# Will this change to a Trainium2 kernel pass its check?

The kernel runs 3 model parts in a row (pythia, phi, minicpm) on the 8 cores of one Trainium2 chip. It is written with Tile and Bass and kept as a source tree under src/, which a build step joins into one file. The check builds it, runs it in the instruction-level simulator with the race detector on, and compares the outputs with a reference. The source before the change passes.

## The change

~~~diff
--- a/src/common/exchange.py
+++ b/src/common/exchange.py
@@ -22,7 +22,7 @@
         self.cc = self.collective.__enter__()
         self.slots = list(self.cc.sems)
         self.sent = self.slots.pop() if counted else None
-        self.triggers, self.sources, self.told, self.own, self.settled = [], [], 0, 0, 0
+        self.triggers, self.sources, self.told, self.own, self.settled, self.last_engines = [], [], 0, 0, 0, 0
     def close(self):
         assert not self.slots, "flows of the block that nothing uses"
         for view in self.sources:
@@ -79,6 +79,7 @@
     def all_to_root(self, flow, pieces, arrived):
         self.sources += [here for _, here in pieces(0)]
         engines = sum(mask.bit_count() for mask in ROOT_ENGINES)
+        self.last_engines = engines
         for arm in arms(self.tc, ENG.Pool):
             root = arm.chip[0]
             transfers = [
@@ -90,17 +91,16 @@
             ]
             self.cc.remote_dma_fused(transfers, local_sem=self.sent)
             if arm.rank == 0:
-                self.cc.wait_inc(flow.slot, CORES * engines, acquire=[arrived])
-            self._settle(arm, engines)
+                self.cc.wait_inc(flow.slot, CORES * engines, acquire=arrived)
     def settle(self):
         if self.told:
             for arm in arms(self.tc, ENG.Pool):
-                self._settle(arm)
+                self._settle(arm, self.last_engines)
         else:
-            self._settle(None)
+            self._settle(None, self.last_engines)
         for view in self.sources:
             self.arena.check_view(view)
-        self.settled, self.sources, self.told, self.own = len(self.triggers), [], 0, 0
+        self.settled, self.sources, self.told, self.own, self.last_engines = len(self.triggers), [], 0, 0, 0
     def _settle(self, arm, more=0):
         broadcasts = len(self.triggers) - self.settled
         count = broadcasts * self.nc.gpsimd.remote_dma_broadcast_local_sem_inc + more
--- a/src/common/packing.py
+++ b/src/common/packing.py
@@ -5,7 +5,7 @@
 WAYS = (
     (600, 5), (300, 5), (600, 3), (1024, 3), (300, 8), (600, 4), (1536, 4), (1024, 4), (600, 2), (2048, 4), (1536, 2)
 )
-FOUND = (600, 4, 0)
+FOUND = (600, 4, 1)
 SEEDS, ROUNDS, HEAT = 3, 1500, 500
 ORDERS = (
     lambda t: (-t[2], t[1], -t[0]),
--- a/src/main.py
+++ b/src/main.py
@@ -24,9 +24,9 @@
     "minicpm.score phi.settled",
     "minicpm.more",
     "minicpm.context phi.last minicpm.context phi.last",
-    "minicpm.mix phi.out0 phi.last",
+    "minicpm.mix phi.out0 phi.out0 phi.last",
     "minicpm.x2 phi.last minicpm.x2",
-    "minicpm.ffn phi.leave phi.out0 minicpm.ffn phi.stores phi.out1 phi.out1 minicpm.ffn phi.stores minicpm.ffn phi.end",
+    "minicpm.ffn phi.leave minicpm.ffn phi.stores phi.out1 phi.out1 minicpm.ffn phi.stores minicpm.ffn phi.end",
 )
 def input_shard_spec():
     return shards_of(LAYERS)
--- a/src/minicpm/config.py
+++ b/src/minicpm/config.py
@@ -16,7 +16,8 @@
 FL = 800
 KT_F = 6
 REM = 32
-NB = 80
+GW = 640
+HW = GW // 2
 EPS = 1e-6
 SCALE = 0.102062073
 WINDOW = 32
@@ -34,5 +35,8 @@
     columns=("w_q", "w_kv", "w_o", "w_gate", "w_up"), rows=("w_down",),
     lat_past=(EVERY, None, None), rot_past=(EVERY, None, None), w_uk=(None, EVERY, None),
 )
-FLOWS = 6
+QUERIES = slice(0, HL * ROW)
+LATENT = slice(HL * ROW, HL * ROW + KV)
+MIXED = slice(1536, 1536 + GW)
+FLOWS = 5
 
--- a/src/minicpm/constants.py
+++ b/src/minicpm/constants.py
@@ -1,3 +1,4 @@
+from concourse import bass
 from src.common.base import ALU, CORES
 from src.common.constants import selection
 from src.minicpm.config import B, BL, C, H, KV, QW, ROT, ROW_COS, ROW_END, ROW_GC, ROW_SIN
@@ -42,4 +43,7 @@
     dve.tensor_copy(k.idp[:], k.ident[:].rearrange("p (s m) -> p s m", s=2)[:, :, 0:H])
 def late_constants(k):
     selection(k, k.s4[:], k.ident[:].rearrange("p (g b) -> p b g", g=4))
+def own_slot(k):
+    k.pool.memset(k.own[:], 0.0)
+    k.copy("p", k.own[:, bass.ds(k.xch.rank(k.pool), 1), :], k.s4[:].unsqueeze(1))
 
--- a/src/minicpm/ffn.py
+++ b/src/minicpm/ffn.py
@@ -1,9 +1,7 @@
 from src.common.base import ACT, ALU, D, KD, P
-from src.common.exchange import all_to_all
 from src.common.norm import inverse_rms, sum_over
 from src.common.pe import GROUPS
-from src.common.reduce import pe_sum
-from src.minicpm.config import B, DOWN, EPS, GATE_UP, KT_F, NB, NL, REM
+from src.minicpm.config import B, DOWN, EPS, GATE_UP, GW, HW, KT_F, REM
 COLUMNS = ((0, 192), (192, 192), (384, 192), (576, 224))
 def _gate_up_bank(k, rows=slice(0, P)):
     return k.whole("gate_up")[rows, 0:448].rearrange("p (j n) -> p j n", j=2)
@@ -49,38 +47,40 @@
     for g, (rows, bank) in enumerate(zip(GROUPS, banks)):
         k.copy_words("va"[g % 2], k.hidt[rows].rearrange("p t b -> p (t b)"), bank[rows, 0 : KT_F * B])
     k.copy_words("a", k.hidr[:], banks[3][0:REM, rest])
+def down_bank(k, half):
+    return k.whole("down", half)[:, 0:HW]
 def residual(k):
+    for half in range(2):
+        for g, rows in enumerate(GROUPS):
+            k.mm(down_bank(k, half)[rows, :], k.own[:, 2 * g + half, :], k.part[:], start=True)
+def down(k):
+    def tile_(hid, w, half, groups=range(4)):
+        for g in groups:
+            at = GW * (g - groups[0]) + HW * half
+            k.mm(down_bank(k, half)[GROUPS[g], :], hid, w[:, at : at + HW])
+    for hid, w in ((k.hidr[:], k.wdr[:]), *((k.hidt[:, t, :], DOWN.of(k.wd, t)) for t in (0, 1, 4, 2, 3))):
+        for half in range(2):
+            tile_(hid, w, half)
+    for half, letter in enumerate("va"):
+        for n, groups in enumerate((range(2), range(2, 4))):
+            tile_(k.hidt[:, KT_F - 1, :], k.wdl[n][:], half, groups)
+        k.copy(letter, k.psend[:, HW * half : HW * half + HW], down_bank(k, half))
+def send_shares(k):
+    def pieces(rank):
+        there = k.shares[rank // 4][GROUPS[rank % 4], :]
+        return [(there[:, GW * g : GW * g + GW], k.psend[rows, :]) for g, rows in enumerate(GROUPS)]
+    k.xch.all_to_root(k.xch.flow(), pieces, k.shares)
+def sum_shares(k):
+    for half, letter in enumerate("va"):
+        acc = k.whole("out", half)[:, 0:HW]
+        for n, shares in enumerate(k.shares):
+            for g, rows in enumerate(GROUPS):
+                at = GW * g + HW * half
+                k.xch.reader(k.mm(acc[rows, :], k.s4[:], shares[:, at : at + HW], start=n == 0))
+        k.copy(letter, k.fin[:, HW * half : HW * half + HW], acc)
+def store_out(k):
     for g, rows in enumerate(GROUPS):
-        k.mm(k.whole("out")[rows, 0:NB], k.s4[:], k.part[:, NB * g : NB * g + NB], start=True)
-def down(k):
-    parts = [(k.whole("down", n), *cores) for n, cores in enumerate(((0, 4), (4, 2), (6, 2)))]
-    def tile_(hid, w, parts, first_core=0, start=False):
-        w = w.rearrange("p (s n) -> p s n", n=NL)
-        for bank, s, n in parts:
-            s -= first_core
-            for g, rows in enumerate(GROUPS):
-                k.mm(bank[rows, 0 : n * NB], hid, w[:, s : s + n, NB * g : NB * g + NB], start=start)
-    tile_(k.hidr[:], k.wdr[:], parts, start=True)
-    for t in (0, 1, 4, 2, 3):
-        tile_(k.hidt[:, t, :], DOWN.of(k.wd, t), parts)
-    last = k.hidt[:, KT_F - 1, :]
-    tile_(last, k.wdl[0][:], parts[:1])
-    tile_(last, k.wdl[1][:], parts[1:], first_core=4)
-    for letter, (bank, s, n) in zip("vav", parts):
-        k.copy(letter, k.psend[:, s : s + n].rearrange("p s n -> p (s n)"), bank[:, 0 : n * NB])
-def send_shares(k):
-    all_to_all(k, k.precv[:], k.psend[:], "R p S f -> S p R f")
-def sum_shares(k):
-    pe_sum(k, k.whole("out")[:, 0:NB], k.precv[:])
-    k.copy("a", k.fin[:], k.whole("out")[:, 0:NB])
-def send_out(k):
-    columns = lambda rank, g: slice(NL * rank + NB * g, NL * rank + NB * g + NB)
-    pieces = lambda rank: [(k.rows_of_out[:, columns(rank, g)], k.fin[rows, :]) for g, rows in enumerate(GROUPS)]
-    k.xch.all_to_root(k.xch.flow(), pieces, k.rows_of_out)
-def store_out(k):
-    for half, queue in enumerate((k.sp, k.act)):
-        columns = slice(D // 2 * half, D // 2 * half + D // 2)
-        k.xch.store(queue, k.out[:, columns], k.rows_of_out[:, columns])
+        k.xch.store((k.sp, k.act)[g % 2], k.out[:, GW * g : GW * g + GW], k.fin[rows, :])
 def ffn(k):
     square_x2(k)
     k.x2_is_here, *_ = apply_g_m(k)
@@ -98,8 +98,8 @@
     yield
     k.wait("shares")
     sum_shares(k)
-    send_out(k)
+    store_out(k)
     yield
-    store_out(k)
+    k.xch.settle()
     k.xch.close()
 
--- a/src/minicpm/front.py
+++ b/src/minicpm/front.py
@@ -59,7 +59,7 @@
     for h, (bank, _) in enumerate(where):
         k.copy("va"[bank], dst[:, h, 0:C], outs[h])
 def _to_sequences(k, there, here):
-    all_to_all(k, there[:], here[:], "R (S i) f -> S (R i) f", i=BL)
+    all_to_all(k, there, here[:], "R (S i) f -> S (R i) f", i=BL)
 def send_new_latent(k):
     _to_sequences(k, k.kvrecv, k.kvsend)
 def send_queries(k):
--- a/src/minicpm/layer.py
+++ b/src/minicpm/layer.py
@@ -1,8 +1,8 @@
-from src.common.base import BANK, BF16, D, P
+from src.common.base import BANK, BF16, P
 from src.common.layer import Layer
 from src.minicpm import config, plan
 from src.minicpm.attention import context_stage, more, score
-from src.minicpm.config import B
+from src.minicpm.config import B, LATENT, MIXED, QUERIES
 from src.minicpm.ffn import ffn
 from src.minicpm.front import absorb, ask, keys, prepare, turn_x
 from src.minicpm.loads import cache as cache_loads, gate_up, query_weights, rope_keys_of_all, vectors, w_o, w_q, w_uv
@@ -14,6 +14,7 @@
 def cache(k):
     k.stream.run("minicpm_cache", cache_loads(k, 0, 1))
 def more_cache(k):
+    k.pool.memset(k.inbox[:], 0.0)
     k.stream.run("minicpm_more_cache", [*rope_keys_of_all(k), *cache_loads(k, 2)], k.xch.last_send)
 def early(k):
     k.stream.run("minicpm_early", [w_uv(k), w_o(k)])
@@ -32,9 +33,11 @@
     def start(self):
         self.banks = [self.bank("whole", [P, BANK], at=n) for n in range(8)]
         self.banks16 = [b[:].bitcast(BF16) for b in self.banks]
-    def receives(self):
-        self.rows_of_out = self.nc.dram_tensor("minicpm_rows", [B, D], BF16)[:, :]
-        return [t[:] for t in (self.qrecv, self.kvrecv, self.mrecv, self.x2t, self.precv)] + [self.rows_of_out]
+    def receives(self, other):
+        self.shares = [other, self.inbox[:]]
+        self.qrecv, self.kvrecv = (self.inbox[0:B, cols] for cols in (QUERIES, LATENT))
+        self.mrecv = self.inbox[:, MIXED]
+        return [self.inbox[:], self.x2t[:]]
     def whole(self, purpose, at=None):
         return self.banks[self.bank_number(purpose, at)][:]
     def whole16(self, purpose, at=None):
--- a/src/minicpm/mix.py
+++ b/src/minicpm/mix.py
@@ -2,6 +2,7 @@
 from src.common.exchange import all_gather
 from src.common.pe import GROUPS
 from src.minicpm.config import B, HE, HL, NL
+from src.minicpm.constants import own_slot
 from src.minicpm.ffn import clear_gate_slots, load_silu_table, residual
 from src.minicpm.loads import last, late
 def apply_w_uv(k):
@@ -19,7 +20,7 @@
     k.copy("a", k.mixrow[:, NL + 3 * HE :], k.whole("heads", 2)[:, 0 : 2 * HE])
     k.copy("v", k.mixrow[:, NL : NL + 3 * HE], k.whole("heads", 1)[:, 0 : 3 * HE])
 def send_mix(k):
-    all_gather(k, k.mrecv[:], [(k.mrecv[:], k.mixrow[0::8, :])], "R p f -> S (R p) f")
+    all_gather(k, k.mrecv, [(k.mrecv, k.mixrow[0::8, :])], "R p f -> S (R p) f")
 def transpose_mix(k):
     dst = k.mixt[:].bitcast(F32).rearrange("p c j (r i) -> p c j r i", r=CORES)
     for c in range(5):
@@ -52,6 +53,7 @@
     flat = lambda ap: ap.rearrange("p t b -> p (t b)")
     all_gather(k, flat(k.x2t[:]), [(flat(k.x2t[:]), flat(k.x2s[0::2]))], "R p f -> S (R p) f")
 def mix(k):
+    own_slot(k)
     apply_w_uv(k)
     send_mix(k)
     k.stream.run("minicpm_late", late(k), k.xch.triggers[-1])
--- a/src/minicpm/plan.py
+++ b/src/minicpm/plan.py
@@ -1,7 +1,7 @@
 from src.common.arena import held
 from src.common.base import CORES, D, F32, KD, P
 from src.minicpm.config import (
-    B, BL, C, DOWN, FL, GATE_UP, GATE_UP_IN, H, HE, HL, HQ, KT_F, KV, NB, NL, Q, QW, REM, ROT, ROW, ROW_END, ST,
+    B, BL, C, DOWN, FL, GATE_UP, GATE_UP_IN, GW, H, HE, HL, HQ, KT_F, KV, NL, Q, QW, REM, ROT, ROW, ROW_END, ST,
     WINDOW,
 )
 TILES = {
@@ -45,8 +45,6 @@
     "qt": held([HQ, HL * B], "ask absorb"),
     "qsend": held([B, HL * ROW], "absorb more"),
     "kvsend": held([B, KV], "ask more"),
-    "qrecv": held([B, HL * ROW], "more_cache score"),
-    "kvrecv": held([B, KV], "more_cache keys"),
     "nrow": held([B, KV], "keys", F32),
     "nturn": held([B, ROT], "keys", F32),
     "dexp": held([B, CORES, KV], "keys score"),
@@ -73,7 +71,7 @@
     **{f"dg{i}": held([P, 2, H], "context") for i in range(2)},
     "ctxt": held([P, 2, BL, H], "context mix"),
     "mixrow": held([P, 640], "mix ffn"),
-    "mrecv": held([P, 640], "more_cache x2"),
+    "inbox": held([P, D], "more_cache ffn"),
     "mixt": held([P, 5, 4, B], "x2"),
     "part": held([P, NL], "x2 ffn"),
     "x2s": held([B, KD, B], "x2 ffn"),
@@ -86,13 +84,13 @@
     "hid": held([P, 224], "ffn"),
     "hidt": held([P, KT_F, B], "ffn"),
     "hidr": held([REM, B], "ffn"),
-    "psend": held([P, CORES, NB], "ffn"),
-    "precv": held([P, CORES, NB], "more_cache ffn"),
-    "fin": held([P, NB], "ffn"),
+    "own": held([P, CORES, B], "mix ffn"),
+    "psend": held([P, GW], "ffn"),
+    "fin": held([P, GW], "ffn"),
 }
 BANKS = {
     "whole": (0, 1, 2, 3, 4, 5, 6, 7),
-    "wait": {"queries": 3, "mix": 2, "x2": 0, "activation": 2, "hid": 2, "shares": 0},
+    "wait": {"queries": 3, "mix": 2, "x2": 0, "activation": 2, "hid": 4, "shares": 7},
     "x": (0, 1),
     "rows": 0,
     "rms": 2,
@@ -118,7 +116,7 @@
     "gate_up": 1,
     "squares": 7,
     "hid": (0, 1, 3, 4),
-    "down": (2, 7, 0),
-    "out": 6,
+    "down": (2, 6),
+    "out": (0, 1),
 }
 
--- a/src/phi/down.py
+++ b/src/phi/down.py
@@ -100,7 +100,7 @@
     k.xch.settle()
     k.xch.close()
     k.gathered = [k.nc.dram_tensor(f"phi_rows{tt}", [P, D], BF16)[:, :] for tt in range(TT)]
-    shared = [*(recv[:] for recv in k.recv), *k.gathered, *k.heir.receives()]
+    shared = [*(recv[:] for recv in k.recv), *k.gathered, *k.heir.receives(k.recv[0][:])]
     k.xch.open(shared, FLOWS + k.heir.FLOWS)
     finish_qk(k, 1)
     project_v(k, 1, 0, 20)
--- a/src/phi/out.py
+++ b/src/phi/out.py
@@ -20,5 +20,5 @@
         rows_of(k, tt).store_all(k, queue, k.out[tt * P : (tt + 1) * P, :], after)
     store(0, k.sp, k.heir.activated)
     yield
-    store(1, k.act)
+    store(1, k.pool)
 
--- a/src/phi/plan.py
+++ b/src/phi/plan.py
@@ -54,7 +54,7 @@
     "mix": held([P, TT, MIXED * P], "down third"),
     **{f"mixT{tt}": held([P, MIXED, P], ("down", "third last")[tt]) for tt in range(TT)},
     **{f"partial{tt}": held([P, D], ("down settled", "third end")[tt]) for tt in range(TT)},
-    **{f"recv{tt}": held([P, D], f"values out{tt}") for tt in range(TT)},
+    **{f"recv{tt}": held([P, D], ("values end", "values out1")[tt]) for tt in range(TT)},
     "recv_ahead": held([P, 2, NL], "qkv second"),
     "ahead": held([P, 3 * AHEAD], "down out1"),
     "mine": held([2 * AHEAD, 1, NL], "second values"),
~~~

## Review

The change moves the final all_to_root of minicpm to send shares into an inbox and into phi's recv0, and postpones the settle of local counts. Does src/common/exchange.py keep told, the settle count and the local sem consistent for all_to_root?

~~~text
$ cat -n src/common/exchange.py | sed -n '79,158p'
79	    def all_to_root(self, flow, pieces, arrived):
80	        self.sources += [here for _, here in pieces(0)]
81	        engines = sum(mask.bit_count() for mask in ROOT_ENGINES)
82	        for arm in arms(self.tc, ENG.Pool):
83	            root = arm.chip[0]
84	            transfers = [
85	                bass.RemoteDMATransfer(
86	                    dma_engine_mask=mask, srcs=[bass.Src(here)],
87	                    dsts=[bass.Dst(there, rid=root.rid, pnc=root.pnc, write_sem=flow.slot.sem)],
88	                )
89	                for mask, (there, here) in zip(ROOT_ENGINES, pieces(arm.rank))
90	            ]
91	            self.cc.remote_dma_fused(transfers, local_sem=self.sent)
92	            if arm.rank == 0:
93	                self.cc.wait_inc(flow.slot, CORES * engines, acquire=[arrived])
94	            self._settle(arm, engines)
95	    def settle(self):
96	        if self.told:
97	            for arm in arms(self.tc, ENG.Pool):
98	                self._settle(arm)
99	        else:
100	            self._settle(None)
101	        for view in self.sources:
102	            self.arena.check_view(view)
103	        self.settled, self.sources, self.told, self.own = len(self.triggers), [], 0, 0
104	    def _settle(self, arm, more=0):
105	        broadcasts = len(self.triggers) - self.settled
106	        count = broadcasts * self.nc.gpsimd.remote_dma_broadcast_local_sem_inc + more
107	        if self.told:
108	            count += (self.told if arm.rank else self.own) * arm.engines(arm.rank, 0)
109	        if count:
110	            self.cc.wait_inc(self.sent, count, acquire_for_writing=self.sources, block_collective=True)
111	    def rank(self, queue):
112	        if queue not in self.ranks:
113	            self.ranks[queue] = queue.partition_id()
114	        return self.ranks[queue]
115	    def store(self, queue, out, here, after=None):
116	        inst = queue.dma_start(out=out, in_=here, cond=self.rank(queue) == 0)
117	        if after is not None:
118	            hold(self.tc, inst.ins, after, "a store that is not urgent")
119	def all_to_all(k, there, here, word, **sizes):
120	    flow = k.xch.flow()
121	    k.xch.scatter(flow, there, here, word, **sizes)
122	    k.xch.arrive(flow, there)
123	def all_gather(k, whole, parts, word):
124	    flow = k.xch.flow()
125	    for there, here in parts:
126	        k.xch.gather(flow, there, here, word)
127	    k.xch.arrive(flow, whole)
128	def hand_on(k, flow, x, mine):
129	    chunks = mine.shape[1]
130	    k.xch.gather(flow, x.rearrange("p (c r f) -> p c r f", c=chunks, r=CORES), mine, "R p c f -> S p c R f")
131	    k.xch.arrive(flow, x)
132	class Rows:
133	    def __init__(self, mine, everyone, by_token=False, cut=((slice(None), slice(None)),)):
134	        self.mine, self.all, self.by_token, self.cut = mine, everyone, by_token, cut
135	    @classmethod
136	    def in_dram(cls, k, name, mine, by_token=False):
137	        shape = list(mine.shape)
138	        shape[0 if by_token else 1] *= CORES
139	        return cls(mine, k.nc.dram_tensor(name, shape, mine.dtype)[:, :], by_token)
140	    @classmethod
141	    def in_groups(cls, mine, everyone, tokens):
142	        w = mine.shape[1]
143	        cut = [(slice(rows.start, rows.start + tokens), slice(w * g, w * g + w)) for g, rows in enumerate(PE_GROUPS)]
144	        return cls(mine, everyone, True, cut)
145	    def _of(self, whole, rank, n=1):
146	        size = whole.shape[0 if self.by_token else 1] // CORES
147	        part = slice(size * rank, size * (rank + n))
148	        return whole[part, :] if self.by_token else whole[:, part]
149	    def pieces(self, rank):
150	        return [(self._of(self.all, rank)[:, cols], self.mine[rows]) for rows, cols in self.cut]
151	    def store_own(self, k, queue, out, after=None):
152	        k.xch.store(queue, self._of(out, 0), self.mine, after)
153	    def store_all(self, k, queue, out, after=None):
154	        k.xch.store(queue, out, self.all, after)
155	    def store_others(self, k, queue, out, after=None):
156	        k.xch.store(queue, self._of(out, 1, CORES - 1), self._of(self.all, 1, CORES - 1), after)
~~~

Lines 79-110 show the old code settling inside all_to_root with engines; in the diff, the new code settles only in settle. The plan lines of the diff show wait banks (activation 2, x2 0) and down (2, 7, 0); the change makes down (2, 6) and starts it in residual. Where is residual called in src/minicpm/mix.py, relative to waits?

~~~text
$ cat -n src/minicpm/mix.py | sed -n '1,80p'
1	from src.common.base import CORES, F32, P
2	from src.common.exchange import all_gather
3	from src.common.pe import GROUPS
4	from src.minicpm.config import B, HE, HL, NL
5	from src.minicpm.ffn import clear_gate_slots, load_silu_table, residual
6	from src.minicpm.loads import last, late
7	def apply_w_uv(k):
8	    ctx = k.ctxt[:].rearrange("p c i m -> p c (i m)")
9	    parts = [(0, range(HL)), (1, range(3)), (2, range(3, HL))]
10	    for bank, heads in parts:
11	        for c in range(2):
12	            for h in heads:
13	                for j in range(4):
14	                    r = 2 * j + min(bank, 1)
15	                    m, col = CORES * h + r, HE * (h - heads[0])
16	                    out = k.whole("heads", bank)[32 * j : 32 * j + 25, col : col + HE]
17	                    k.mm(out, ctx[:, c, m : m + 121 : 5], k.wuv[:, c, HL * r + h, :], start=h == heads[0] and c == 0)
18	    k.copy("a", k.mixrow[:, 0:NL], k.whole("heads", 0)[:, 0:NL])
19	    k.copy("a", k.mixrow[:, NL + 3 * HE :], k.whole("heads", 2)[:, 0 : 2 * HE])
20	    k.copy("v", k.mixrow[:, NL : NL + 3 * HE], k.whole("heads", 1)[:, 0 : 3 * HE])
21	def send_mix(k):
22	    all_gather(k, k.mrecv[:], [(k.mrecv[:], k.mixrow[0::8, :])], "R p f -> S (R p) f")
23	def transpose_mix(k):
24	    dst = k.mixt[:].bitcast(F32).rearrange("p c j (r i) -> p c j r i", r=CORES)
25	    for c in range(5):
26	        k.tr(k.whole16("mix", c)[:, 0:P], k.mrecv[:, c::5])
27	        src = k.whole("mix", c)[:, 0:64].rearrange("p (r j i) -> p j r i", r=CORES, j=4)
28	        k.copy("av"[c % 2], dst[:, c], src)
29	def _half(half):
30	    return slice(NL // 2 * half, NL // 2 * half + NL // 2)
31	def open_w_o(k):
32	    for half in range(2):
33	        k.mm(k.whole("w_o", half)[0:B, 0 : NL // 2], k.ident[0:B, 0:B], k.xs[:, _half(half)], start=True)
34	def apply_w_o(k):
35	    for c in range(5):
36	        for half in range(2):
37	            for j, rows in enumerate(GROUPS):
38	                out = k.whole("w_o", half)[rows, 0 : NL // 2]
39	                k.mm(out, k.mixt[:, c, j, :], k.wo[:, j, c, _half(half)], start=c == 0 and j > 0)
40	    for half, letter in enumerate("va"):
41	        k.copy(letter, k.part[:, _half(half)], k.whole("w_o", half)[:, 0 : NL // 2])
42	def transpose_x2(k):
43	    out = [k.whole("x2", h)[64 * h : 64 * h + B, 0 : 10 * B].rearrange("p (t b) -> p t b", b=B) for h in range(2)]
44	    for n in range(10):
45	        for h in range(2):
46	            t = 2 * n + h
47	            cols = k.part[:, t::10] if t < 10 else k.part[:, t : t + 10 * (B - 1) + 1 - 10 : 10]
48	            k.mm(out[h][0 : cols.shape[1], n, :], cols, k.s4[:], start=n == 0)
49	    k.copy("v", k.x2s[0:31, 0:10], out[0][0:31])
50	    return k.copy("a", k.x2s[0:31, 10:20], out[1][0:31])
51	def send_x2(k):
52	    flat = lambda ap: ap.rearrange("p t b -> p (t b)")
53	    all_gather(k, flat(k.x2t[:]), [(flat(k.x2t[:]), flat(k.x2s[0::2]))], "R p f -> S (R p) f")
54	def mix(k):
55	    apply_w_uv(k)
56	    send_mix(k)
57	    k.stream.run("minicpm_late", late(k), k.xch.triggers[-1])
58	    load_silu_table(k)
59	def x2(k):
60	    k.wait("mix")
61	    open_w_o(k)
62	    transpose_mix(k)
63	    apply_w_o(k)
64	    transpose_x2(k)
65	    send_x2(k)
66	    k.stream.run("minicpm_last", last(k), k.xch.triggers[-1])
67	    residual(k)
68	    clear_gate_slots(k)
69	    yield
70	    k.wait("x2")
~~~

Residual is called in mix.py line 67. What is the order of yields and waits in the stage function ffn?

~~~text
$ cat -n src/minicpm/ffn.py | sed -n '80,110p'
80	def store_out(k):
81	    for half, queue in enumerate((k.sp, k.act)):
82	        columns = slice(D // 2 * half, D // 2 * half + D // 2)
83	        k.xch.store(queue, k.out[:, columns], k.rows_of_out[:, columns])
84	def ffn(k):
85	    square_x2(k)
86	    k.x2_is_here, *_ = apply_g_m(k)
87	    yield
88	    sum_of_squares(k)
89	    gate_up(k, (*range(0, 10, 2), *range(1, 10, 2)))
90	    rms_of_x2(k)
91	    gate_up(k, (*range(10, KD, 2), *range(11, KD, 2)))
92	    k.activated = gated_activation(k)
93	    k.wait("activation")
94	    hid_transposes(k)
95	    k.wait("hid")
96	    down(k)
97	    send_shares(k)
98	    yield
99	    k.wait("shares")
100	    sum_shares(k)
101	    send_out(k)
102	    yield
103	    store_out(k)
104	    k.xch.close()
~~~

The activation wait stands in ffn.py line 93, before down. Which banks are used from line 81 of src/minicpm/plan.py on?

~~~text
$ cat -n src/minicpm/plan.py | sed -n '80,124p'
80	    "x2t": held([P, KD, B], "more_cache ffn"),
81	    "h2t": held([P, KD, B], "ffn"),
82	    "sq2": held([P, KD, B], "ffn"),
83	    "sqs": held([P, B], "ffn"),
84	    "r2": held([P, 1], "ffn", F32),
85	    "gz": held([P, 224], "mix ffn", F32),
86	    "hid": held([P, 224], "ffn"),
87	    "hidt": held([P, KT_F, B], "ffn"),
88	    "hidr": held([REM, B], "ffn"),
89	    "psend": held([P, CORES, NB], "ffn"),
90	    "precv": held([P, CORES, NB], "more_cache ffn"),
91	    "fin": held([P, NB], "ffn"),
92	}
93	BANKS = {
94	    "whole": (0, 1, 2, 3, 4, 5, 6, 7),
95	    "wait": {"queries": 3, "mix": 2, "x2": 0, "activation": 2, "hid": 2, "shares": 0},
96	    "x": (0, 1),
97	    "rows": 0,
98	    "rms": 2,
99	    "w_uk": (1, 2),
100	    "new": 1,
101	    "queries": 2,
102	    "turned": 0,
103	    "absorbed": (0, 1),
104	    "rope": 3,
105	    "keys": (0, 2),
106	    "staging": (((2, 3), (2, 3)), ((2, 3), (0, 1)), ((4, 5), (6, 7)), ((4, 5), (6, 7))),
107	    "position": (6, 7),
108	    "columns": 7,
109	    "received": (3, 0, 1),
110	    "scores": ((0, 1, 2, 3), (4, 5, 6, 7)),
111	    "weights": {(0, 0): (0, 1), (0, 2): (2, 3), (1, 0): (1, 3), (1, 2): (4, 5), (1, 3): (1, 3)},
112	    "context": (0, 2),
113	    "reciprocals": (2, 6),
114	    "heads": (0, 1, 2),
115	    "mix": (0, 1, 3, 4, 7),
116	    "w_o": (2, 6),
117	    "x2": (3, 4),
118	    "gate_up": 1,
119	    "squares": 7,
120	    "hid": (0, 1, 3, 4),
121	    "down": (2, 7, 0),
122	    "out": 6,
123	}
~~~

Residual in mix.py line 67 precedes the activation wait in ffn.py line 93, whose bank is 2, now also the down bank holding the residual. What does idle in src/common/layer.py write, and where?

~~~text
$ cat -n src/common/layer.py | sed -n '1,60p'
1	from src.common.arena import Scope
2	from src.common.base import ACT, ALU, F32, P
3	from src.common.constants import zeros
4	from src.common.exchange import Exchange
5	from src.common.pipeline import Handshake
6	from src.common.stream import Stream
7	class Core:
8	    def __init__(self, tc, arena):
9	        self.tc, self.nc, self.arena = tc, tc.nc, arena
10	        self.stream, self.xch, self.hands = Stream(tc), Exchange(tc, arena), Handshake(tc)
11	        self.shared = Scope(arena, "shared")
12	class Layer(Scope):
13	    def __init__(self, core, ins, out):
14	        super().__init__(core.arena, self.NAME, core.shared)
15	        self.tc, self.nc, self.ins, self.out = core.tc, core.nc, ins, out
16	        self.stream, self.xch, self.hands = core.stream, core.xch, core.hands
17	        nc = core.nc
18	        self.pe, self.act, self.dve, self.pool, self.sp = nc.tensor, nc.scalar, nc.vector, nc.gpsimd, nc.sync
19	        self.start()
20	    def start(self):
21	        pass
22	    def mm(self, out, weights, moving, start=False, stop=True):
23	        return self.pe.matmul(out, weights, moving, start=start, stop=stop, skip_group_check=True)
24	    def tr(self, out, in_, ident=None):
25	        return self.pe.transpose(out, in_, self.ident[:] if ident is None else ident)
26	    def idle(self, out, wait, moving=None):
27	        moving = zeros(self, out.shape[-1]) if moving is None else moving
28	        return [self.mm(out, zeros(self, P), moving, start=True) for _ in range(self.WARM[wait])]
29	    def engine(self, letter):
30	        return {"v": self.dve, "a": self.act, "p": self.pool}[letter]
31	    def copy(self, letter, out, in_):
32	        engine = self.engine(letter)
33	        return (engine.copy if letter == "a" else engine.tensor_copy)(out=out, in_=in_)
34	    def copy_words(self, letter, out, in_):
35	        return self.copy(letter, out.bitcast(F32), in_.bitcast(F32))
36	    def add(self, letter, out, in0, in1):
37	        return self.engine(letter).tensor_tensor(out=out, in0=in0, in1=in1, op=ALU.add)
38	    def mul(self, letter, out, in0, in1):
39	        return self.engine(letter).tensor_tensor(out=out, in0=in0, in1=in1, op=ALU.mult)
40	    def affine(self, letter, out, in_, gain, bias=None):
41	        if letter == "a":
42	            if bias is None:
43	                return self.act.mul(out, in_, gain)
44	            return self.act.activation(out=out, in_=in_, func=ACT.Identity, scale=gain, bias=bias)
45	        add = {} if bias is None else {"op1": ALU.add}
46	        return self.engine(letter).tensor_scalar(out=out, in0=in_, scalar1=gain, scalar2=bias, op0=ALU.mult, **add)
47	    def gelu(self, out, in_, bias):
48	        return self.act.activation(out=out, in_=in_, func=ACT.Gelu_apprx_tanh, bias=bias, scale=1.0)
~~~

Lines 26-28 show idle writing zeros under start=True. How does the minicpm layer define wait?

~~~text
$ cat -n src/minicpm/layer.py | sed -n '1,80p'
1	from src.common.base import BANK, BF16, D, P
2	from src.common.layer import Layer
3	from src.minicpm import config, plan
4	from src.minicpm.attention import context_stage, more, score
5	from src.minicpm.config import B
6	from src.minicpm.ffn import ffn
7	from src.minicpm.front import absorb, ask, keys, prepare, turn_x
8	from src.minicpm.loads import cache as cache_loads, gate_up, query_weights, rope_keys_of_all, vectors, w_o, w_q, w_uv
9	from src.minicpm.mix import mix, x2
10	def hand(k):
11	    k.stream.run("minicpm_queries", query_weights(k))
12	def fetch(k):
13	    k.stream.run("minicpm_vectors", [*vectors(k), *w_q(k, 1)])
14	def cache(k):
15	    k.stream.run("minicpm_cache", cache_loads(k, 0, 1))
16	def more_cache(k):
17	    k.stream.run("minicpm_more_cache", [*rope_keys_of_all(k), *cache_loads(k, 2)], k.xch.last_send)
18	def early(k):
19	    k.stream.run("minicpm_early", [w_uv(k), w_o(k)])
20	def filled(k):
21	    k.stream.run("minicpm_filled", gate_up(k, "filled"))
22	class MiniCPM(Layer):
23	    NAME = "minicpm"
24	    TILES, BANKS, SHARDS, WARM = plan.TILES, plan.BANKS, config.SHARDS, config.WARM
25	    FLOWS = config.FLOWS
26	    STAGES = {
27	        "hand": hand, "fetch": fetch, "cache": cache, "more_cache": more_cache, "prepare": prepare,
28	        "early": early, "filled": filled, "turn": turn_x, "ask": ask, "absorb": absorb, "keys": keys, "score": score,
29	        "more": more,
30	        "context": context_stage, "mix": mix, "x2": x2, "ffn": ffn,
31	    }
32	    def start(self):
33	        self.banks = [self.bank("whole", [P, BANK], at=n) for n in range(8)]
34	        self.banks16 = [b[:].bitcast(BF16) for b in self.banks]
35	    def receives(self):
36	        self.rows_of_out = self.nc.dram_tensor("minicpm_rows", [B, D], BF16)[:, :]
37	        return [t[:] for t in (self.qrecv, self.kvrecv, self.mrecv, self.x2t, self.precv)] + [self.rows_of_out]
38	    def whole(self, purpose, at=None):
39	        return self.banks[self.bank_number(purpose, at)][:]
40	    def whole16(self, purpose, at=None):
41	        return self.banks16[self.bank_number(purpose, at)]
42	    def wait(self, name, moving=None):
43	        return self.idle(self.whole("wait", name), name, moving)
~~~

Lines 26-28 and 43 show wait writing the whole bank with zeros under start=True, for activation on bank 2. Do the sizes of config.py keep QUERIES, LATENT and MIXED apart in the inbox?

~~~text
$ cat -n src/minicpm/config.py | sed -n '1,40p'
1	from src.common.base import EVERY, KD, shards
2	from src.common.stream import Chunks
3	B = 32
4	BL = 4
5	HL = 5
6	H = 40
7	HQ = 96
8	QW = HL * HQ
9	HE = 64
10	ROT = 32
11	C = 256
12	ROW = C + ROT
13	KV = 36
14	ST = 16
15	NL = 320
16	FL = 800
17	KT_F = 6
18	REM = 32
19	NB = 80
20	EPS = 1e-6
21	SCALE = 0.102062073
22	WINDOW = 32
23	Q = Chunks((0, 14), (14, 20))
24	GATE_UP = Chunks((0, 3), (3, 6), (6, 9), (9, 11), (11, 15), (15, 18), (18, 20))
25	GATE_UP_IN = ("filled", "filled", "score", "score", "more", "context", "context")
26	DOWN = Chunks((0, 2), (2, 4), (4, 5))
27	ROW_GC = 0
28	ROW_COS = ROW_GC + C
29	ROW_SIN = ROW_COS + 32
30	ROW_END = ROW_SIN + 32
31	WARM = {"queries": 1, "mix": 1, "x2": 5, "activation": 4, "hid": 1, "shares": 8}
32	ROW_BYTES = 2048
33	SHARDS = shards(
34	    columns=("w_q", "w_kv", "w_o", "w_gate", "w_up"), rows=("w_down",),
35	    lat_past=(EVERY, None, None), rot_past=(EVERY, None, None), w_uk=(None, EVERY, None),
36	)
37	FLOWS = 6
~~~

Config gives QUERIES 0 to 1440, LATENT 1440 to 1476, MIXED 1536 to 2176: apart. The wait writes four times for activation (WARM, config.py line 31). What do the pages of docs/ say about the start flag of a matrix product into PSUM?

~~~text
$ grep -rnE 'start=True|start_flag|start flag|accumulat.*start|overwrit' docs
(library or docs, not printed)
~~~

Which lines of src/ set the length of BANK and the tile of zeros?

~~~text
$ grep -rnE 'BANK =|def zeros|BANK,|^    return k\.shared|def bank' src
src/pythia/config.py:1:from src.common.base import BANK, CORES, D, KD, P, PAIRS, shards
src/common/base.py:14:HALF_BANK, BANK = 256, 512
src/common/arena.py:62:    def bank_number(self, owner, purpose, at):
src/common/arena.py:67:    def bank(self, owner, purpose, at, shape, dtype):
src/common/arena.py:99:    def bank(self, purpose, shape, dtype=F32, at=None):
src/common/arena.py:101:    def bank_number(self, purpose, at=None):
src/common/constants.py:3:from src.common.base import ALU, AX, BANK, F32, P
src/common/constants.py:15:def zeros_and_identity(k):
src/common/constants.py:27:def zeros(k, cols):
src/phi/config.py:1:from src.common.base import BANK, CORES, D, KD, P, shards
src/phi/up.py:1:from src.common.base import ALU, BANK, KD, P
src/phi/up.py:12:FIRST_IN_BANK = ((0, 0), (0, 3), (0, 6), (1, 0), (1, 4), (1, 8))
src/phi/qkv.py:1:from src.common.base import BANK, P
src/minicpm/layer.py:1:from src.common.base import BANK, BF16, D, P
~~~

The grep in docs/ pointed to docs/trainium-docs/memories/02-psum.md, lines 105 to 173. What does the page say of a bank when a later start=True covers it, as the activation wait does to bank 2?

~~~text
$ cat -n docs/trainium-docs/memories/02-psum.md | sed -n '105,130p'
(library or docs, not printed)
~~~

What tile of zeros does line 28 of src/common/layer.py use, and how many columns does it give?

~~~text
$ cat -n src/common/constants.py | sed -n '10,45p'
10	    "identf": held([P, P], "all", F32),
11	    "ones": held([P, P], "all"),
12	    "eps": held([P, 1], "all", F32),
13	    "mhalf": held([P, 4], "all", F32),
14	}
15	def zeros_and_identity(k):
16	    k.dve.memset(k.mask[:], 0.0)
17	    k.dve.memset(k.eps[:], EPS)
18	    make_identity(k.nc, k.ident[:])
19	def finish_constants(k):
20	    k.pool.affine_select(
21	        out=k.mask[:, OPEN:], in_=k.mask[:, OPEN:], compare_op=ALU.is_ge, fill=MASKED, base=0, pattern=[[-1, P]],
22	        channel_multiplier=1,
23	    )
24	    k.pool.memset(k.ones[:], 1.0)
25	    k.pool.memset(k.mhalf[:], -0.5)
26	    k.copy("p", k.identf[:], k.ident[:])
27	def zeros(k, cols):
28	    return k.mask[:, 0:cols] if cols <= OPEN else k.mask[:, 0:1].to_broadcast([P, cols])
29	def causal_block(k):
30	    return k.mask[:, OPEN:].unsqueeze(1)
31	def selection(k, out, blocks):
32	    with k.nc.allow_low_precision("sums of one-hot rows are exact"):
33	        k.dve.tensor_reduce(out, blocks, AX.X, ALU.add)
~~~

The lines read show that a start=True product overwrites its columns and that zeros gives zeros, here over 512 columns of bank 2. The settling rule of the library and the packing after the change remain unread.

## Verdict

1. The change sends whole partial rows to the root, into the inbox and recv0, and puts the residual through own into the down banks, now (2, 6).
2. Before, residual wrote bank 6, and no wait bank was 6. down opened bank 2 with start=True after the activation and hid waits.
3. Now residual (mix.py line 69 after the change) writes banks 2 and 6, and down only adds. The diff moves wait hid to 4 and shares to 7, but activation stays on 2.
4. ffn.py line 93 follows residual on the tensor engine: layer.py lines 26-28 issue four products of zeros with start=True over 512 columns and 128 rows. They replace columns 0 to 319 by zeros; down then adds to zeros.
5. Half 0 loses the residual: output columns 0-319, 640-959, 1280-1599 and 1920-2239. This weighs most.
6. Inbox: QUERIES 0-1440, LATENT 1440-1476 and MIXED 1536-2176 are apart. Shares follow x2 of the root, which follows its mrecv reads.
7. Local count: settle adds the engines to the broadcasts and told, as the old call did.

Forecast: wrong values.

## The check

~~~text
tile_stack_pythia_phi_minicpm.py: 47 modules, 2972 lines
Relative error of output 0 in the simulator: 3.905e-03
Relative error of output 1 in the simulator: 5.840e-03
Relative error of output 2 in the simulator: 6.782e-01
E   AssertionError: relative error 6.782134e-01 > 2e-2 in output 2
E   assert 0.6782134472495631 < 0.02
1 failed
~~~

## Finding the cause

The run fails in output 2 with a relative error of 0.678, as the lost residual half would give. Which lines of src/minicpm/plan.py and ffn.py, as changed, name the wait, down, hid and squares banks?

~~~text
$ grep -rnE '"wait"|"down":|"out":|"hid":|"squares":|"gate_up":|"x2":|"w_o":|"wait\(|k\.wait|start=' src/minicpm
src/minicpm/mix.py:18:                    k.mm(out, ctx[:, c, m : m + 121 : 5], k.wuv[:, c, HL * r + h, :], start=h == heads[0] and c == 0)
src/minicpm/mix.py:34:        k.mm(k.whole("w_o", half)[0:B, 0 : NL // 2], k.ident[0:B, 0:B], k.xs[:, _half(half)], start=True)
src/minicpm/mix.py:40:                k.mm(out, k.mixt[:, c, j, :], k.wo[:, j, c, _half(half)], start=c == 0 and j > 0)
src/minicpm/mix.py:49:            k.mm(out[h][0 : cols.shape[1], n, :], cols, k.s4[:], start=n == 0)
src/minicpm/mix.py:62:    k.wait("mix")
src/minicpm/mix.py:72:    k.wait("x2")
src/minicpm/config.py:32:WARM = {"queries": 1, "mix": 1, "x2": 5, "activation": 4, "hid": 1, "shares": 8}
src/minicpm/layer.py:31:        "context": context_stage, "mix": mix, "x2": x2, "ffn": ffn,
src/minicpm/layer.py:46:        return self.idle(self.whole("wait", name), name, moving)
src/minicpm/front.py:24:        k.mm(out[GROUPS[t % 4], :], k.xt[:, t, :], weights(t), start=t < 4)
src/minicpm/front.py:31:    k.mm(out, k.s4[:], k.kvpart[:], start=True)
src/minicpm/front.py:44:        k.mm(k.whole("turned")[:, B * h : B * h + B], k.qpart[:, HQ * h : HQ * h + P], k.s4[:], start=h == 0)
src/minicpm/front.py:55:        k.mm(rope[:, h, :], k.qt[64:96, B * h : B * h + B], k.rope[64:96, :], start=h == 0)
src/minicpm/front.py:57:        k.mm(outs[h], k.qt[0:HE, B * h : B * h + B], k.wukt[:, h].rearrange("e n c -> e (n c)"), start=True)
src/minicpm/constants.py:16:    k.mm(rows_everywhere(k), k.ones[0:1, :], k.rows[:, 0:ROW_END], start=True)
src/minicpm/plan.py:84:    "hid": held([P, 224], "ffn"),
src/minicpm/plan.py:93:    "wait": {"queries": 3, "mix": 2, "x2": 0, "activation": 2, "hid": 4, "shares": 7},
src/minicpm/plan.py:114:    "w_o": (2, 6),
src/minicpm/plan.py:115:    "x2": (3, 4),
src/minicpm/plan.py:116:    "gate_up": 1,
src/minicpm/plan.py:117:    "squares": 7,
src/minicpm/plan.py:118:    "hid": (0, 1, 3, 4),
src/minicpm/plan.py:119:    "down": (2, 6),
src/minicpm/plan.py:120:    "out": (0, 1),
src/minicpm/attention.py:30:            k.mm(scores_bank(k, pair, g)[64 * s : 64 * s + 64, :], k.qr[rows, i, :], keys, start=True)
src/minicpm/attention.py:70:                    k.mm(out[:, n, s, :], k.lat[i][:, t, n::2], ptw[:, s, b, :, u], start=start)
src/minicpm/attention.py:83:    k.wait("queries")
src/minicpm/ffn.py:29:        k.mm(acc[rows, :], k.sqs[:], k.ones[:, 0:1], start=True)
src/minicpm/ffn.py:35:            k.mm(out, k.h2t[:, t, :], GATE_UP.of(k.wg, t, 2)[:, :, a : a + w], start=t == 0)
src/minicpm/ffn.py:55:            k.mm(down_bank(k, half)[rows, :], k.own[:, 2 * g + half, :], k.part[:], start=True)
src/minicpm/ffn.py:79:                k.xch.reader(k.mm(acc[rows, :], k.s4[:], shares[:, at : at + HW], start=n == 0))
src/minicpm/ffn.py:93:    k.wait("activation")
src/minicpm/ffn.py:95:    k.wait("hid")
src/minicpm/ffn.py:99:    k.wait("shares")
src/minicpm/cache.py:44:        k.mm(rows[pair], sel, k.dexp[:].rearrange("q r j -> q (r j)"), start=True)
src/minicpm/cache.py:59:            k.mm(out, k.nlat[:, pair, cols], k.ident[:, 0:P:64], start=pair == 0 and n == 0)
src/minicpm/cache.py:68:                k.mm(out[rows, pair : pair + 1], k.qe[:, n, 2 * pair + s, :], col, start=pair == 0 and n == 0)
~~~

Which banks do the phi stages that run among the ffn stages take in src/phi?

~~~text
$ grep -rnE 'open_down\(|"down":|"sum":|bank_number|\.bank\(|\.scratch\(' src/phi
src/phi/down.py:16:def open_down(k, tt, chunks, banks=None):
src/phi/down.py:18:        k.down_acc[tt, c] = banks[k.bank_number("down", [tt, c])] if banks else k.bank("down", [P, CW], at=[tt, c])
src/phi/down.py:43:    acc = k.bank("ahead", [rows, NL])
src/phi/down.py:57:        acc = k.heir.banks[k.bank_number("sum", [tt, half])][:, 0:HW]
src/phi/down.py:62:    open_down(k, 0, range(CHUNKS))
src/phi/down.py:110:    open_down(k, 1, PAIRED[0])
src/phi/down.py:156:            open_down(k, 1, [c], k.heir.banks)
src/phi/norm.py:8:    acc = k.bank("gains", [P, KC, 2, KS])
src/phi/norm.py:16:    tiles = [k.bank("turned", [P, n, TT, P], dtype, [c, h]) for h in range(KC // n)]
src/phi/norm.py:41:    acc = k.bank("spread", [P, 2, T])
src/phi/layer.py:25:        "qkv": qkv, "down": down,
src/phi/plan.py:78:    "down": ((0, 1, 2, 4, 5), (4, 5, 7, 5, 7)),
src/phi/plan.py:80:    "sum": ((3, 4), (3, 4)),
src/phi/up.py:16:    k.up_acc = [k.bank("up", [P, BANK], at=n) for n in range(6)]
src/phi/up.py:73:    k.idle(k.scratch("wait", OPEN), "up")
src/phi/attention.py:8:    turned = k.bank("heads", [E, 2 * HL, P], BF16, tt)
src/phi/attention.py:12:    k.scores_of[tt] = [k.bank("scores", [P, 2, n], at=[tt, pair]) for pair in range(2)]
src/phi/attention.py:27:    turned = k.bank("probs", [P, 2, n, P], BF16, [tt, pair])
src/phi/attention.py:32:    m = k.bank("mix", [P, HL, E], at=tt)
src/phi/attention.py:40:    turned = k.bank("turned_mix", [P, MIXED, P], BF16, tt)
src/phi/qkv.py:11:        k.qk_acc[tt] = k.bank("qk", [P, 2, BANK], at=tt)
src/phi/qkv.py:18:        k.v_acc[tt] = k.bank("v", [P, NL], at=tt)
~~~

The first grep shows activation still on bank 2 at plan.py line 93 and down on (2, 6); the second shows phi sums on banks 3 and 4 and the down banks of its last turn on 4, 5 and 7. Does moving the activation wait to bank 0 restore output 2?

The message names output 2 with a relative error of 0.678 and no race. residual, called from x2, writes k.part through own into the down banks (2, 6), and the later down only adds to them. Between the two stands k.wait("activation") at line 93 of src/minicpm/ffn.py. Its bank at line 93 of src/minicpm/plan.py is 2, and idle in src/common/layer.py, line 28, runs four products of zeros with start=True over all 512 columns and 128 rows. The residual of half 0 is replaced by zeros before down adds to it. The change set this off with "down": (2, 6) and the residual in those banks, while it moved the hid and shares waits but not the activation wait. Bank 0 holds no unread values then: the x2 wait writes it before, the transposes of hid after.

~~~diff
--- a/src/minicpm/plan.py
+++ b/src/minicpm/plan.py
@@ -90,7 +90,7 @@
 }
 BANKS = {
     "whole": (0, 1, 2, 3, 4, 5, 6, 7),
-    "wait": {"queries": 3, "mix": 2, "x2": 0, "activation": 2, "hid": 4, "shares": 7},
+    "wait": {"queries": 3, "mix": 2, "x2": 0, "activation": 0, "hid": 4, "shares": 7},
     "x": (0, 1),
     "rows": 0,
     "rms": 2,
~~~

The check will likely pass: both halves of the residual survive until down adds to them, and output 2 should fall to an error below 0.02, near that of the other outputs. No new race is expected, since the products of zeros in bank 0 run on the tensor engine ahead of the transposes into it.

~~~text
tile_stack_pythia_phi_minicpm.py: 47 modules, 2972 lines
Relative error of output 0 in the simulator: 3.905e-03
Relative error of output 1 in the simulator: 5.840e-03
Relative error of output 2 in the simulator: 7.451e-03
1 passed
~~~

## Why

The change makes residual, called in the x2 stage of minicpm, write the down banks 2 and 6, and down then adds to them. Between the two, k.wait("activation") in ffn.py issues four products of zeros with start=True over its whole wait bank, which the changed plan.py left at 2. The residual of half 0 was thus replaced by zeros, and output 2 had a relative error of 0.678. Moving this wait alone to bank 0 brought the error to 7.451e-03, and the check passed.

In both versions that passed, the waits between residual and the reading of its banks used other banks (residual in bank 6 before the change, in banks 2 and 6 after the fix); in the failed version one wait wrote zeros over bank 2 while it held half of the residual.

Read before the verdict: src/common/exchange.py:79-158, src/minicpm/mix.py:1-80, src/minicpm/ffn.py:80-110, src/minicpm/plan.py:80-124, src/common/layer.py:1-60, src/minicpm/layer.py:1-80, src/minicpm/config.py:1-40, docs/trainium-docs/memories/02-psum.md:105-130, src/common/constants.py:10-45.
